# Will this change to a Trainium2 kernel pass its check?

The kernel runs 3 model parts in a row (gemma270, modernb, openelm) on the 8 cores of one Trainium2 chip. It is written with Tile and Bass and kept as a source tree under src/, which a build step joins into one file. The check builds it, runs it in the instruction-level simulator with the race detector on, and compares the outputs with a reference. The source before the change passes.

## The change

~~~diff
--- a/src/common/matmul.py
+++ b/src/common/matmul.py
@@ -1,9 +1,10 @@
 def chain(core, out, pairs, start=True, stop=True):
     last = len(pairs) - 1
     for i, (lhsT, rhs) in enumerate(pairs):
-        core.nc.tensor.matmul(out, lhsT, rhs, start=start and i == 0, stop=stop and i == last)
+        done = core.nc.tensor.matmul(out, lhsT, rhs, start=start and i == 0, stop=stop and i == last)
+    return done
 def project(core, out, weight, cols, act, tiles):
-    chain(core, out, [(weight[:, k, cols], act[:, k, :]) for k in range(tiles)])
+    return chain(core, out, [(weight[:, k, cols], act[:, k, :]) for k in range(tiles)])
 def cols(i, n=128):
     return slice(i * n, (i + 1) * n)
 
--- a/src/common/order.py
+++ b/src/common/order.py
@@ -1,3 +1,4 @@
+from contextlib import ExitStack, contextmanager
 from concourse import mybir
 def ins_of(x):
     return getattr(x, "ins", x)
@@ -5,4 +6,10 @@
     info = mybir.DependencyInfo(mybir.DependencyClass.NoSync, mybir.DependencyReason.DATA)
     for e in earlier:
         core.tc.add_manual_dep(ins_of(later), ins_of(e).name, info, reason="order set by hand")
+@contextmanager
+def behind(core, *earlier):
+    with ExitStack() as stack:
+        for e in earlier:
+            stack.enter_context(core.tc.issue_after(ins_of(e)))
+        yield
 
--- a/src/common/rope.py
+++ b/src/common/rope.py
@@ -24,5 +24,6 @@
         v.tensor_tensor(b[:, :, e, :], x[:, :, 1 - e, :], s[:, e, :].unsqueeze(1).to_broadcast(shape), ALU.mult)
     for e in range(2):
         split = lambda t: t[:, :, e, :].rearrange("p h (b q) -> p h b q", q=32)
-        v.tensor_tensor(rows(e), split(a), split(b), ALU.add)
+        done = v.tensor_tensor(rows(e), split(a), split(b), ALU.add)
+    return done
 
--- a/src/common/softmax.py
+++ b/src/common/softmax.py
@@ -32,7 +32,7 @@
     return inv
 def scaled_identity(core, inv, rows):
     d = core.tmp("diag", [P, P], BF16, 3)
-    core.nc.vector.tensor_scalar(d[0:rows, 0:rows], core.tile("ident")[0:rows, 0:rows], inv[0:rows, 0:1], None, ALU.mult)
+    core.nc.gpsimd.tensor_scalar(d[0:rows, 0:rows], core.tile("ident")[0:rows, 0:rows], inv[0:rows, 0:1], 1.0, ALU.mult, ALU.mult)
     return d
 def spread_inverse(core, ps, diag):
     out = core.tmp("inverse", [P, P], F32)
--- a/src/gemma270/attend.py
+++ b/src/gemma270/attend.py
@@ -3,6 +3,7 @@
 from src.common.hw import ALU, BF16, P
 from src.common.matmul import chain
 from src.gemma270.config import A, B
+from src.gemma270.qkv import row_scales
 BANK_KEYS = 512
 def key_tile(j):
     return (A, j) if j < A.key_tiles else (B, j - A.key_tiles)
@@ -36,7 +37,7 @@
         ps = view(core.arena.bank(g.turn_banks[core.turns % 2], [512], BF16), 4, P)
         for j in range(size):
             nc.tensor.transpose(ps[:, j, :], p[:, (first + j) * P : (first + j + 1) * P], core.tile("ident")[:])
-        copy = nc.vector.tensor_copy if core.turns % 2 else nc.scalar.copy
+        copy = nc.vector.tensor_copy if core.turns % 3 == 2 else nc.scalar.copy
         copy(pt[:, first : first + size, :], ps[:, 0:size, :])
         core.turns += 1
     ps = view(core.arena.bank(g.mix_bank, [256]), 2, P)
@@ -52,6 +53,7 @@
     for e in range(2):
         nc.vector.tensor_tensor(out[:, e], rows(ps[:, e, :]), rows(inverse), ALU.mult)
 def attend(core, i, g):
+    row_scales(core, i, g)
     core.turns = core.scores = 0
     waiting = None
     rq = core.tile(f"g{i}.rq{g.tag}")
--- a/src/gemma270/ffn.py
+++ b/src/gemma270/ffn.py
@@ -9,7 +9,8 @@
     def down(f):
         for o in range(DIM_TILES):
             start, stop = f == 0 and o == 0, f == HIDDEN_TILES - 1
-            nc.tensor.matmul(acc[:, o, :], w[f"{s}w_down{f // 4}"][:, f % 4, cols(o)], hid[:, f, :], start=start, stop=stop, skip_group_check=True)
+            done = nc.tensor.matmul(acc[:, o, :], w[f"{s}w_down{f // 4}"][:, f % 4, cols(o)], hid[:, f, :], start=start, stop=stop, skip_group_check=True)
+        return done
     step = g.hidden_step
     for j, first in enumerate(range(0, HIDDEN_TILES, step)):
         ps = core.arena.bank(HIDDEN_BANKS[j % 2], [step * 2 * n])[:, 0 : step * 2 * n].rearrange("p (f j n) -> p f j n", f=step, j=2)
@@ -24,6 +25,6 @@
             if f >= 0:
                 down(f)
     for f in range(HIDDEN_TILES - step, HIDDEN_TILES):
-        down(f)
-    return acc, sums
+        done = down(f)
+    return acc, sums, done
 
--- a/src/gemma270/output.py
+++ b/src/gemma270/output.py
@@ -1,7 +1,7 @@
 from src.common import exchange
 from src.common.arena import view
 from src.common.hw import BF16
-from src.gemma270.config import DIM_TILES, GROUPS
+from src.gemma270.config import DIM_TILES
 def finish(core, g):
     core.nc.vector.tensor_copy(core.tile("g.y")[:, :, g.cols], core.tile("g.x" + g.tag)[:])
 def send(core, g, banks):
@@ -19,9 +19,8 @@
     core.gathered[name] = whole
     with exchange.opened(core, [whole], 1) as cc:
         exchange.gather(core, cc, 0, [(whole[:, :, :], rows, "R p f -> S R p f", None)], whole)
-def store(core):
+def store(core, g):
     out = core.outs[0][:, :].rearrange("(i r s) f -> r i (s f)", r=8, s=2)
-    for g in GROUPS:
-        part = out[:, g.first // 2 : (g.first + g.size) // 2, :]
-        core.nc.sync.dma_start(out=part, in_=core.gathered["y0" + g.tag][:, :, :])
+    part = out[:, g.first // 2 : (g.first + g.size) // 2, :]
+    core.nc.sync.dma_start(out=part, in_=core.gathered["y0" + g.tag][:, :, :])
 
--- a/src/gemma270/plan.py
+++ b/src/gemma270/plan.py
@@ -28,8 +28,8 @@
                 Buf(s + "k" + t, [2, m], BF16, s + "pre" + t, s + "att" + t),
                 Buf(s + "v" + t, [256], BF16, s + "pre" + t, s + "att" + t, parts=m),
                 Buf(s + "q" + t, [2, g.blocks, 4, 32], BF16, s + "pre" + t, s + "att" + t),
-                Buf(s + "qsq" + t, [2, g.blocks, 4, 32], BF16, s + "pre" + t, s + "pre" + t),
-                Buf(s + "rq" + t, [g.blocks], F32, s + "pre" + t, s + "att" + t),
+                Buf(s + "qsq" + t, [2, g.blocks, 4, 32], BF16, s + "pre" + t, s + "att" + t),
+                Buf(s + "rq" + t, [g.blocks], F32, s + "att" + t, s + "att" + t),
                 Buf(s + "keys" + t, [8, 2, m], BF16, s + "pre" + t, s + "attB"),
                 Buf(s + "vals" + t, [g.key_tiles, 256], BF16, s + "pre" + t, s + "attB"),
                 Buf(s + "mix" + t, [2, 4, m], BF16, s + "att" + t, s + "out" + t),
--- a/src/gemma270/qkv.py
+++ b/src/gemma270/qkv.py
@@ -31,12 +31,16 @@
         ps = core.arena.bank(QUERY_BANKS[j], [heads * 2 * n])[:, 0 : heads * 2 * n].rearrange("p (h e n) -> p h e n", h=heads, e=2)
         for a in range(heads):
             for e in range(2):
-                project(core, ps[:, a, e, :], core.stream[s + "w_q"], cols(2 * (first + a) + e), h, DIM_TILES)
+                done = project(core, ps[:, a, e, :], core.stream[s + "w_q"], cols(2 * (first + a) + e), h, DIM_TILES)
         part = slice(first, first + heads)
         rows = lambda t, e: t[:, e, :, part, :].rearrange("p b h q -> p h b q")
         for e in range(2):
             core.nc.scalar.activation(rows(sq, e), ps[:, :, e, :].rearrange("p h (b q) -> p h b q", q=32), ACT.Square)
-        rope.turn_queries(core, lambda e: rows(q, e), ps, c, sn, heads, n)
+        turned = rope.turn_queries(core, lambda e: rows(q, e), ps, c, sn, heads, n)
+    return done, turned
+def row_scales(core, i, g):
+    s = f"g{i}."
+    sq = core.tile(s + "qsq" + g.tag)
     sums = core.arena.bank(g.sum_bank, [g.blocks])
     for b in range(g.blocks):
         flat = lambda e: sq[:, e, b].rearrange("p h q -> p (h q)")
@@ -54,5 +58,5 @@
         exchange.gather(core, cc, 0, [(all_keys[:].rearrange("p r e n -> p r (e n)"), flat, "R p f -> S p R f", None)], all_keys)
         values(core, i, g, h)
         exchange.gather(core, cc, 1, [(all_vals[:], core.tile(s + "v" + g.tag)[:], "R (j i) e -> S (R i) j e", dict(i=16))], all_vals)
-        queries(core, i, g, h)
+        return queries(core, i, g, h)
 
--- a/src/schedule.py
+++ b/src/schedule.py
@@ -1,6 +1,7 @@
 from src.common import consts, core as core_module
 from src.common.arena import Arena, Buf
 from src.common.hw import BF16, F32
+from src.common.order import behind
 from src.common.stream import Stream
 from src.gemma270 import attend as g_attend, config as g_config, ffn as g_ffn, load as g_load, output as g_output, plan as g_plan, project as g_project, qkv as g_qkv
 from src.gemma270.config import A, B
@@ -53,34 +54,41 @@
     m_load.to_columns(core)
     m_load.mask(core)
 def gemma(core):
-    keys, vals = o_plan.cache(core)
+    keys, _ = o_plan.cache(core)
+    first, rest = g_plan.weights(core.ins, 0)[4:6], g_plan.weights(core.ins, 0)[6:]
     g_qkv.tables(core, 0)
-    g_qkv.qkv(core, 0, A)
+    _, turned = g_qkv.qkv(core, 0, A)
+    core.stream.run(first)
     core.stream.hold(core.tile("g0.keysA"), core.tile("g0.valsA"))
-    core.stream.run([*g_plan.weights(core.ins, 0)[4:], *g_plan.weights(core.ins, 1), keys, *m_plan.weights(core.ins)])
-    g_load.mask(core)
-    g_qkv.qkv(core, 0, B)
-    late(core)
-    out_b = None
+    core.stream.run([*rest, *g_plan.weights(core.ins, 1), keys, *m_plan.weights(core.ins)])
+    with behind(core, turned):
+        g_load.mask(core)
+    last = g_qkv.qkv(core, 0, B)
+    with behind(core, *last):
+        late(core)
+    ffn_b = None
     for i in range(2):
-        g_attend.attend(core, i, A)
+        with behind(core, *([ffn_b[2]] if i else [])):
+            g_attend.attend(core, i, A)
         g_project.project_out(core, i, A)
         if i:
-            g_project.add_normed(core, B, *out_b, g_config.G_M2 + 5 * (i - 1))
+            g_project.add_normed(core, B, *ffn_b[:2], g_config.G_M2 + 5 * (i - 1))
             g_qkv.qkv(core, i, B)
-        out_a = g_ffn.ffn(core, i, A)
-        g_attend.attend(core, i, B)
-        g_project.add_normed(core, A, *out_a, g_config.G_M2 + 5 * i)
+        ffn_a = g_ffn.ffn(core, i, A)
+        with behind(core, ffn_a[2]):
+            g_attend.attend(core, i, B)
+        g_project.add_normed(core, A, *ffn_a[:2], g_config.G_M2 + 5 * i)
         if i == 0:
             g_qkv.tables(core, 1)
             g_qkv.qkv(core, 1, A)
         else:
             g_output.finish(core, A)
         g_project.project_out(core, i, B)
-        out_b = g_ffn.ffn(core, i, B)
-    g_project.add_normed(core, B, *out_b, g_config.G_M2 + 5)
+        ffn_b = g_ffn.ffn(core, i, B)
+    g_project.add_normed(core, B, *ffn_b[:2], g_config.G_M2 + 5)
     g_output.finish(core, B)
     g_output.send(core, A, (4, 5))
+    g_output.store(core, A)
 def run(tc, stack, ins, outs):
     arena = Arena(tc, stack, buffers(), STAGES)
     scratch = stack.enter_context(tc.sbuf_pool(name="scratch", bufs=2))
@@ -90,8 +98,10 @@
     gemma(core)
     o_cache.key_columns(core)
     m_qkv.qkv(core)
+    weights = o_plan.weights(core.ins)
+    core.stream.run([*o_plan.cache(core)[1:], *weights[:3]])
     core.stream.hold(core.tile("m.keys"), core.tile("m.vals"))
-    core.stream.run([*o_plan.cache(core)[1:], *o_plan.weights(core.ins)])
+    core.stream.run(weights[3:])
     m_attend.attend(core)
     g_output.send(core, B, (0, 1))
     m_project.project_out(core)
@@ -103,7 +113,7 @@
     o_qkv.place(core)
     o_attend.attend(core)
     o_project.project_out(core)
-    g_output.store(core)
+    g_output.store(core, B)
     m_output.store(core)
     o_ffn.ffn(core)
     o_output.finish(core)
~~~

## Review

Nothing has been printed yet apart from the change, which moves stream runs, adds issue_after ordering, moves row_scales into attend and moves a store of the gathered rows. What does src/schedule.py set as order and buffers around these lines?

~~~text
$ cat -n src/schedule.py | sed -n '1,80p'
1	from src.common import consts, core as core_module
2	from src.common.arena import Arena, Buf
3	from src.common.hw import BF16, F32
4	from src.common.stream import Stream
5	from src.gemma270 import attend as g_attend, config as g_config, ffn as g_ffn, load as g_load, output as g_output, plan as g_plan, project as g_project, qkv as g_qkv
6	from src.gemma270.config import A, B
7	from src.modernb import attend as m_attend, config as m_config, ffn as m_ffn, load as m_load, output as m_output, plan as m_plan, project as m_project, qkv as m_qkv
8	from src.openelm import attend as o_attend, cache as o_cache, config as o_config, ffn as o_ffn, output as o_output, plan as o_plan, project as o_project, qkv as o_qkv
9	STAGES = ["load"] + g_plan.STAGES[:2] + ["late"] + g_plan.STAGES[2:]
10	STAGES += ["o.cache", "m.qkv", "m.att", "m.out", "m.ffn", "o.qkv", "o.att", "o.out", "o.ffn", "end"]
11	def buffers():
12	    shared = [
13	        Buf("tables", [132], F32, "load", "late"),
14	        Buf("gain_rows", [128], BF16, "load", "load", parts=18),
15	        Buf("gain_rows2", [128], BF16, "load", "late", parts=70),
16	        Buf("gains", [88], F32, "load", "end"),
17	        Buf("ident", [128], BF16, "load", "end"),
18	        Buf("ones", [128], BF16, "load", "end"),
19	        Buf("head_ones", [128], BF16, "load", "end"),
20	        Buf("turn", [128], BF16, "late", "end"),
21	        Buf("owner", [4], BF16, "late", "end"),
22	        Buf("where", [2], F32, "load", "late"),
23	        Buf("eps", [8], F32, "load", "end"),
24	    ]
25	    return shared + g_plan.buffers() + m_plan.buffers() + o_plan.buffers()
26	def scale_gains(core, parts):
27	    g = core.tile("gains")
28	    for first, count, scale, shift in parts:
29	        consts.affine(core, g[:, first : first + count], g[:, first : first + count], scale, shift)
30	def begin(core):
31	    core.act.want("Exp")
32	    consts.make(core)
33	    x, turn = g_load.loads(core)
34	    gains = core.tile("gain_rows")
35	    for place, src in consts.gain_pieces(0, g_config.early_gains(core.ins)):
36	        core.nc.scalar.dma_start(out=gains[place], in_=src)
37	    consts.where(core)
38	    weights = g_plan.weights(core.ins, 0)
39	    core.stream.run([x, weights[0], turn, *weights[1:4], *late_loads(core)])
40	    g_load.x_to_columns(core)
41	    consts.gain_columns(core, gains, 0, 18)
42	    root = 640.0**0.5
43	    scale_gains(core, [(g_config.G_A, 10, root, root), (g_config.G_KN, 4, 16.0, 0.0)])
44	    g_load.turns_to_columns(core)
45	def late_loads(core):
46	    rows = g_config.late_gains(core.ins) + m_config.gain_rows(core.ins) + o_config.gain_rows(core.ins)
47	    return [(core.tile("gain_rows2"), consts.gain_pieces(18, rows)), m_load.loads(core), consts.table_load(core)]
48	def late(core):
49	    consts.gain_columns(core, core.tile("gain_rows2"), 18, 88)
50	    root = 640.0**0.5
51	    scale_gains(core, [(g_config.G_A2, 30, root, root), (m_config.G_A, 24, 768.0**0.5, 0.0), (o_config.G_M, 12, 1536.0**0.5, 0.0), (o_config.G_KN, 1, 8.0, 0.0)])
52	    consts.unpack_tables(core)
53	    m_load.to_columns(core)
54	    m_load.mask(core)
55	def gemma(core):
56	    keys, vals = o_plan.cache(core)
57	    g_qkv.tables(core, 0)
58	    g_qkv.qkv(core, 0, A)
59	    core.stream.hold(core.tile("g0.keysA"), core.tile("g0.valsA"))
60	    core.stream.run([*g_plan.weights(core.ins, 0)[4:], *g_plan.weights(core.ins, 1), keys, *m_plan.weights(core.ins)])
61	    g_load.mask(core)
62	    g_qkv.qkv(core, 0, B)
63	    late(core)
64	    out_b = None
65	    for i in range(2):
66	        g_attend.attend(core, i, A)
67	        g_project.project_out(core, i, A)
68	        if i:
69	            g_project.add_normed(core, B, *out_b, g_config.G_M2 + 5 * (i - 1))
70	            g_qkv.qkv(core, i, B)
71	        out_a = g_ffn.ffn(core, i, A)
72	        g_attend.attend(core, i, B)
73	        g_project.add_normed(core, A, *out_a, g_config.G_M2 + 5 * i)
74	        if i == 0:
75	            g_qkv.tables(core, 1)
76	            g_qkv.qkv(core, 1, A)
77	        else:
78	            g_output.finish(core, A)
79	        g_project.project_out(core, i, B)
80	        out_b = g_ffn.ffn(core, i, B)
~~~

The lines show the old order: hold on g0.keysA and g0.valsA at line 59 before one run, late after qkv B, no issue_after anywhere. Which file and lines of lib/ hold the definition of issue_after?

~~~text
$ grep -rnE issue_after lib/concourse
(library or docs, not printed)
~~~

The grep pointed to lib/concourse/tile.py lines 1707 to 1723 and 1825 for issue_after. What does the code near line 1825 queue, and which instructions receive the dependency?

~~~text
$ cat -n lib/concourse/tile.py | sed -n '1764,1835p'
(library or docs, not printed)
~~~

Lines 1817 to 1826 add an issue-order edge to the instructions traced in the block on the engine of the named one, save those that Tile has recorded with a collective's ready signals. What does the stream itself do on run and hold in src/common/stream.py, the file named by the import at line 4 of src/schedule.py?

~~~text
$ cat -n src/common/stream.py | sed -n '1,60p'
1	from concourse import mybir
2	RING = 6
3	class Stream:
4	    def __init__(self, core):
5	        self.core = core
6	        self.tiles = {}
7	        self.sems = [core.tc.alloc_semaphore(f"load{i}") for i in range(RING)]
8	        self.count = 0
9	        self.held = []
10	    def into(self, tile, pieces):
11	        nc = self.core.nc
12	        sem = self.sems[self.count % RING]
13	        self.count += 1
14	        with self.core.tc.tile_critical(name=f"load{self.count}", done={(sem, 16 * len(pieces)): [tile]}):
15	            if self.held:
16	                nc.sync.keepalive_nop([nc.sync.lower_ap(t[:]) for t in self.held])
17	                self.held = []
18	            for place, src in pieces:
19	                nc.sync.dma_start(out=tile[place], in_=src).then_inc(sem, 16)
20	    def load(self, name, source, shape, parts=128):
21	        t = self.core.arena.chunk(name, shape, parts=parts)
22	        self.into(t, source if isinstance(source, list) else [((slice(0, parts),), source)])
23	        self.tiles[name] = t
24	    def run(self, loads):
25	        with self.core.tc.manual_schedule(engines={mybir.EngineType.SP}):
26	            for x in loads:
27	                self.into(*x) if len(x) == 2 else self.load(*x)
28	    def hold(self, *tiles):
29	        self.held += tiles
30	    def __getitem__(self, name):
31	        return self.tiles[name]
32	def rows_of(ap, tiles):
33	    return ap.rearrange("(k p) n -> p k n", k=tiles)
~~~

Stream.run wraps the loads in manual_schedule on SP, each load takes one of RING = 6 semaphores by count, and hold adds a keepalive_nop to the next load. How does Arena place Bufs, chunks and banks in src/common/arena.py?

~~~text
$ cat -n src/common/arena.py | sed -n '1,75p'
1	from src.common.hw import BANK_BYTES, BANK_F32, BF16, F32, P, width
2	SBUF_BYTES = 207 * 1024
3	SCRATCH_BYTES = 29 * 1024
4	class Buf:
5	    def __init__(self, name, shape, dtype, first, last, parts=P):
6	        self.name, self.shape, self.dtype, self.first, self.last, self.parts = name, list(shape), dtype, first, last, parts
7	        size = width(dtype)
8	        for n in shape:
9	            size *= n
10	        self.bytes = -(-size // 32) * 32
11	        self.offset = None
12	def lay_out(bufs, stages):
13	    order = {s: i for i, s in enumerate(stages)}
14	    top, done = 0, []
15	    for b in sorted(bufs, key=lambda b: -b.bytes):
16	        lo, hi = order[b.first], order[b.last]
17	        assert lo <= hi, b.name
18	        near = sorted((d for d in done if order[d.first] <= hi and order[d.last] >= lo), key=lambda d: d.offset)
19	        at = 0
20	        for d in near:
21	            if at + b.bytes <= d.offset:
22	                break
23	            at = max(at, d.offset + d.bytes)
24	        b.offset = at
25	        done.append(b)
26	        top = max(top, at + b.bytes)
27	    return top
28	class Arena:
29	    def __init__(self, tc, stack, bufs, stages):
30	        self.bufs = {b.name: b for b in bufs}
31	        assert len(self.bufs) == len(bufs)
32	        self.fixed = lay_out(bufs, stages)
33	        self.ring_bytes = (SBUF_BYTES - SCRATCH_BYTES - self.fixed) // 64 * 64
34	        print("bytes: fixed", self.fixed, "ring", self.ring_bytes)
35	        assert self.ring_bytes > 0
36	        self.sbuf = stack.enter_context(tc.sbuf_pool(name="arena", bufs=1))
37	        self.psum = stack.enter_context(tc.psum_pool(name="banks", bufs=1))
38	        self.at = 0
39	        self.count = 0
40	        self.tiles = {}
41	    def tile(self, name):
42	        if name not in self.tiles:
43	            b = self.bufs[name]
44	            self.tiles[name] = self.sbuf.tile([b.parts, *b.shape], b.dtype, name=f"a_{b.name}", tag=f"a_{b.name}", offset=b.offset)
45	        return self.tiles[name]
46	    def chunk(self, name, shape, dtype=BF16, parts=P):
47	        size = width(dtype)
48	        for n in shape:
49	            size *= n
50	        size = -(-size // 64) * 64
51	        if self.at + size > self.ring_bytes:
52	            self.at = 0
53	        at, self.at = self.at, self.at + size
54	        return self.sbuf.tile([parts, *shape], dtype, name=f"w_{name}", tag=f"w_{name}", offset=self.fixed + at)
55	    def bank(self, first, shape, dtype=F32, parts=P):
56	        size = width(dtype)
57	        for n in shape:
58	            size *= n
59	        banks = -(-size // BANK_BYTES)
60	        assert first + banks <= 8
61	        self.count += 1
62	        whole = self.psum.tile([P, banks * BANK_F32 * 4 // width(dtype)], dtype, name=f"b{first}_{self.count}", tag=f"b{first}_{self.count}", offset=first * BANK_BYTES)
63	        return whole
64	def view(tile, *dims, parts=P, start=0):
65	    n = 1
66	    for d in dims:
67	        n *= d
68	    flat = tile[0:parts, start : start + n]
69	    if len(dims) == 1:
70	        return flat
71	    names = "abcd"[: len(dims)]
72	    return flat.rearrange(f"p ({' '.join(names)}) -> p {' '.join(names)}", **dict(zip(names, dims)))
~~~

lay_out in arena.py places Bufs first-fit by stage interval, and chunks rotate in the remaining ring, so the longer qsq interval may alter ring_bytes. Hazards named: qsq and rq sharing bytes; chunk waits around the moved holds; issue_after cycles; bank reuse by row_scales. What stages and sizes does src/gemma270/plan.py give?

~~~text
$ cat -n src/gemma270/plan.py | sed -n '1,70p'
1	from src.common.arena import Buf
2	from src.common.hw import BF16, F32, I32
3	from src.common.stream import rows_of
4	from src.gemma270.config import DIM_TILES, GROUPS, HIDDEN_TILES, LAYERS, TOKENS
5	STAGES = ["g0.preA", "g0.preB", "g0.attA", "g0.outA", "g0.ffnA", "g0.attB", "g0.postA", "g1.preA", "g0.outB", "g0.ffnB"]
6	STAGES += ["g1.attA", "g1.outA", "g1.preB", "g1.ffnA", "g1.attB", "g1.postA", "g1.outB", "g1.ffnB", "g1.postB"]
7	def buffers():
8	    n = TOKENS
9	    b = [
10	        Buf("g.x_rows", [2, 640], BF16, "load", "load", parts=80),
11	        Buf("g.turn_rows", [2, 2, 128], BF16, "load", "load", parts=80),
12	        Buf("g.cos", [n], F32, "load", "g1.preA"),
13	        Buf("g.sin", [n], F32, "load", "g1.preA"),
14	        Buf("g.key_pos", [256], I32, "g0.preB", "g0.preB"),
15	        Buf("g.mask", [256], BF16, "g0.preB", "g1.attB"),
16	        Buf("g.y", [DIM_TILES, n], BF16, "g1.postA", "m.out"),
17	    ]
18	    for g in GROUPS:
19	        b.append(Buf("g.x" + g.tag, [DIM_TILES, g.size], F32, "load", "g1.post" + g.tag))
20	        b.append(Buf("g.y_rows" + g.tag, [2, 640], BF16, "g1.postA", "m.out", parts=g.size // 2))
21	    for i in range(LAYERS):
22	        for kind in ("qc", "qs", "kc", "ks"):
23	            b.append(Buf(f"g{i}.{kind}", [2, n], F32, f"g{i}.preA" if i == 0 else "g0.ffnA", f"g{i}.preB"))
24	        for g in GROUPS:
25	            s, t, m = f"g{i}.", g.tag, g.size
26	            b += [
27	                Buf(s + "h" + t, [DIM_TILES, m], BF16, s + "pre" + t, s + "pre" + t),
28	                Buf(s + "k" + t, [2, m], BF16, s + "pre" + t, s + "att" + t),
29	                Buf(s + "v" + t, [256], BF16, s + "pre" + t, s + "att" + t, parts=m),
30	                Buf(s + "q" + t, [2, g.blocks, 4, 32], BF16, s + "pre" + t, s + "att" + t),
31	                Buf(s + "qsq" + t, [2, g.blocks, 4, 32], BF16, s + "pre" + t, s + "pre" + t),
32	                Buf(s + "rq" + t, [g.blocks], F32, s + "pre" + t, s + "att" + t),
33	                Buf(s + "keys" + t, [8, 2, m], BF16, s + "pre" + t, s + "attB"),
34	                Buf(s + "vals" + t, [g.key_tiles, 256], BF16, s + "pre" + t, s + "attB"),
35	                Buf(s + "mix" + t, [2, 4, m], BF16, s + "att" + t, s + "out" + t),
36	                Buf(s + "h2" + t, [DIM_TILES, m], BF16, s + "out" + t, s + "ffn" + t),
37	                Buf(s + "hid" + t, [HIDDEN_TILES, m], BF16, s + "ffn" + t, s + "ffn" + t),
38	            ]
39	    return b
40	def weights(ins, i):
41	    w = lambda name: ins[f"gemma270_{name}"][i]
42	    s = f"g{i}."
43	    loads = [
44	        (s + "w_k", rows_of(w("w_k"), 5), [5, 256]),
45	        (s + "w_v", rows_of(w("w_v"), 5), [5, 256]),
46	        (s + "w_q", rows_of(w("w_q"), 5), [5, 1024]),
47	        (s + "w_o", rows_of(w("w_o"), 8), [8, 640]),
48	    ]
49	    for c in range(4):
50	        cols = slice(512 * c, 512 * c + 512)
51	        loads.append((f"{s}w_gate{c}", rows_of(w("w_gate")[:, cols], 5), [5, 512]))
52	        loads.append((f"{s}w_up{c}", rows_of(w("w_up")[:, cols], 5), [5, 512]))
53	        loads.append((f"{s}w_down{c}", rows_of(w("w_down")[cols, :], 4), [4, 640]))
54	    return loads
~~~

Plan lines 31 to 34 end qsq at pre and keep rq from pre to att, and weights[4:6] are the w_gate0 and w_up0 chunks at lines 49 to 52. In which order does src/gemma270/qkv.py trace keys, values and queries, and where does it use QUERY_BANKS and sum_bank?

~~~text
$ cat -n src/gemma270/qkv.py | sed -n '1,60p'
1	from src.common import exchange, norms, rope
2	from src.common.arena import view
3	from src.common.hw import ACT
4	from src.common.matmul import chain, cols, project
5	from src.gemma270.config import DIM, DIM_TILES, EPS, G_A, G_KN, G_QN, HEAD, KEY_BANK, QUERY_BANKS, VALUE_BANK
6	def tables(core, i):
7	    s = f"g{i}."
8	    cos, sin = core.tile("g.cos"), core.tile("g.sin")
9	    for kind, first in (("k", G_KN), ("q", G_QN)):
10	        lo, hi = core.gain(first + 2 * i), core.gain(first + 2 * i + 1)
11	        rope.pair_tables(core, core.tile(f"{s}{kind}c"), core.tile(f"{s}{kind}s"), cos[:], sin[:], lo, hi)
12	def keys(core, i, g, h):
13	    s, n = f"g{i}.", g.size
14	    ps = view(core.arena.bank(KEY_BANK, [2 * n]), 2, n)
15	    for e in range(2):
16	        project(core, ps[:, e, :], core.stream[s + "w_k"], cols(e), h, DIM_TILES)
17	    r = norms.rms(core, core.arena.bank(g.sum_bank, [n]), ps, 2, n, HEAD, EPS)
18	    c, sn = (core.tile(f"{s}k{x}")[:, :, g.cols] for x in "cs")
19	    rope.turn_key(core, core.tile(s + "k" + g.tag), ps, c, sn, r, n)
20	def values(core, i, g, h):
21	    s, n = f"g{i}.", g.size
22	    ps = core.arena.bank(VALUE_BANK, [256])
23	    chain(core, ps[0:n, 0:256], [(h[:, d, :], core.stream[s + "w_v"][:, d, :]) for d in range(DIM_TILES)])
24	    core.nc.scalar.copy(core.tile(s + "v" + g.tag)[:], ps[0:n, 0:256])
25	def queries(core, i, g, h):
26	    s, n = f"g{i}.", g.size
27	    q, sq = core.tile(s + "q" + g.tag), core.tile(s + "qsq" + g.tag)
28	    heads = 512 // (2 * n)
29	    c, sn = (core.tile(f"{s}q{x}")[:, :, g.cols] for x in "cs")
30	    for j, first in enumerate(range(0, 4, heads)):
31	        ps = core.arena.bank(QUERY_BANKS[j], [heads * 2 * n])[:, 0 : heads * 2 * n].rearrange("p (h e n) -> p h e n", h=heads, e=2)
32	        for a in range(heads):
33	            for e in range(2):
34	                project(core, ps[:, a, e, :], core.stream[s + "w_q"], cols(2 * (first + a) + e), h, DIM_TILES)
35	        part = slice(first, first + heads)
36	        rows = lambda t, e: t[:, e, :, part, :].rearrange("p b h q -> p h b q")
37	        for e in range(2):
38	            core.nc.scalar.activation(rows(sq, e), ps[:, :, e, :].rearrange("p h (b q) -> p h b q", q=32), ACT.Square)
39	        rope.turn_queries(core, lambda e: rows(q, e), ps, c, sn, heads, n)
40	    sums = core.arena.bank(g.sum_bank, [g.blocks])
41	    for b in range(g.blocks):
42	        flat = lambda e: sq[:, e, b].rearrange("p h q -> p (h q)")
43	        chain(core, sums[:, b : b + 1], [(flat(e), core.tile("ones")[:, 0:1]) for e in range(2)])
44	    norms.rstd(core, sums[:, 0 : g.blocks], HEAD, EPS, out=core.tile(s + "rq" + g.tag))
45	def qkv(core, i, g):
46	    s, n = f"g{i}.", g.size
47	    x, h = core.tile("g.x" + g.tag), core.tile(s + "h" + g.tag)
48	    all_keys, all_vals = core.tile(s + "keys" + g.tag), core.tile(s + "vals" + g.tag)
49	    with exchange.opened(core, [all_keys, all_vals], 2) as cc:
50	        r = norms.rms(core, core.arena.bank(g.sum_bank, [n]), x[:], DIM_TILES, n, DIM, EPS)
51	        norms.scale_columns(core, h, x, lambda t: core.gain(G_A + 5 * i + t), r, DIM_TILES)
52	        keys(core, i, g, h)
53	        flat = core.tile(s + "k" + g.tag)[:].rearrange("p e n -> p (e n)")
54	        exchange.gather(core, cc, 0, [(all_keys[:].rearrange("p r e n -> p r (e n)"), flat, "R p f -> S p R f", None)], all_keys)
55	        values(core, i, g, h)
56	        exchange.gather(core, cc, 1, [(all_vals[:], core.tile(s + "v" + g.tag)[:], "R (j i) e -> S (R i) j e", dict(i=16))], all_vals)
57	        queries(core, i, g, h)
~~~

qkv lines 49 to 57 trace keys, their gather, values, their gather, then queries, whose sums use g.sum_bank at line 40; row_scales moves that bank use into attend, which except for group A of layer 0 stands between an ffn and its add_normed. Which banks does src/gemma270/config.py give sum_bank, acc, scores, turn and mix?

~~~text
$ cat -n src/gemma270/config.py | sed -n '1,60p'
1	LAYERS = 2
2	DIM_TILES = 5
3	DIM = 640
4	HEADS = 4
5	HEAD = 256
6	HIDDEN_TILES = 16
7	EPS = 1e-6
8	TOKENS = 160
9	class Group:
10	    def __init__(self, tag, first, size, hidden_step, **banks):
11	        self.tag, self.first, self.size = tag, first, size
12	        self.cols = slice(first, first + size)
13	        self.blocks = size // 32
14	        self.first_block = first // 32
15	        self.key_tiles = size // 16
16	        self.hidden_step = hidden_step
17	        self.score_banks, self.turn_banks, self.mix_bank = banks["scores"], banks["turn"], banks["mix"]
18	        self.out_bank, self.sum_bank = banks["out"], banks["sums"]
19	A = Group("A", 0, 64, 4, scores=(4, 5), turn=(0, 7), mix=6, out=3, sums=3)
20	B = Group("B", 64, 96, 2, scores=(4, 5, 6, 7), turn=(0, 1), mix=2, out=2, sums=1)
21	GROUPS = (A, B)
22	HIDDEN_BANKS = (0, 1)
23	KEY_BANK, VALUE_BANK, QUERY_BANKS = 4, 5, (6, 7)
24	G_A, G_QN, G_KN, G_A2, G_M, G_M2 = 0, 10, 14, 18, 28, 38
25	def gain_row(ins, name, first, count):
26	    return ins[f"gemma270_{name}"].rearrange("l (k p) -> (l k) p", p=128), first, count, 1
27	def early_gains(ins):
28	    return [gain_row(ins, *x) for x in (("g_a", G_A, 10), ("g_kn", G_KN, 4), ("g_qn", G_QN, 4))]
29	def late_gains(ins):
30	    return [gain_row(ins, *x) for x in (("g_a2", G_A2, 10), ("g_m", G_M, 10), ("g_m2", G_M2, 10))]
~~~

config lines 19 and 20 give A sums in bank 3, B sums in bank 1, and A turn banks 0 and 7. Which banks hold the acc and sums that src/gemma270/ffn.py returns for add_normed?

~~~text
$ cat -n src/gemma270/ffn.py | sed -n '1,35p'
1	from src.common.hw import ACT, ALU, BF16, P
2	from src.common.matmul import cols, project
3	from src.gemma270.config import DIM_TILES, HIDDEN_BANKS, HIDDEN_TILES
4	from src.gemma270.project import output_bank
5	def ffn(core, i, g):
6	    nc, s, w, n = core.nc, f"g{i}.", core.stream, g.size
7	    h, hid = core.tile(s + "h2" + g.tag), core.tile(s + "hid" + g.tag)
8	    acc, sums = output_bank(core, g)
9	    def down(f):
10	        for o in range(DIM_TILES):
11	            start, stop = f == 0 and o == 0, f == HIDDEN_TILES - 1
12	            nc.tensor.matmul(acc[:, o, :], w[f"{s}w_down{f // 4}"][:, f % 4, cols(o)], hid[:, f, :], start=start, stop=stop, skip_group_check=True)
13	    step = g.hidden_step
14	    for j, first in enumerate(range(0, HIDDEN_TILES, step)):
15	        ps = core.arena.bank(HIDDEN_BANKS[j % 2], [step * 2 * n])[:, 0 : step * 2 * n].rearrange("p (f j n) -> p f j n", f=step, j=2)
16	        for f in range(step):
17	            c, at = (first + f) // 4, cols((first + f) % 4)
18	            project(core, ps[:, f, 0, :], w[f"{s}w_gate{c}"], at, h, DIM_TILES)
19	            project(core, ps[:, f, 1, :], w[f"{s}w_up{c}"], at, h, DIM_TILES)
20	        a = core.tmp("act", [P, step, n], BF16, 2)
21	        core.act(a[:], ps[:, :, 0, :], ACT.Gelu_apprx_tanh)
22	        nc.vector.tensor_tensor(hid[:, first : first + step, :], a[:], ps[:, :, 1, :], ALU.mult)
23	        for f in range(first - step, first):
24	            if f >= 0:
25	                down(f)
26	    for f in range(HIDDEN_TILES - step, HIDDEN_TILES):
27	        down(f)
28	    return acc, sums
~~~

Which readers in src/gemma270/project.py use acc and sums, and which banks does project_out take between ffn and add_normed?

~~~text
$ cat -n src/gemma270/project.py | sed -n '1,40p'
1	from src.common import norms
2	from src.common.arena import view
3	from src.common.hw import ALU, F32, P
4	from src.common.matmul import chain, cols
5	from src.gemma270.config import DIM, DIM_TILES, EPS, G_A2, G_M
6	def output_bank(core, g):
7	    n = g.size
8	    bank = core.arena.bank(g.out_bank, [DIM_TILES * n])
9	    own = g.sum_bank == g.out_bank
10	    return view(bank, DIM_TILES, n), bank[:, DIM_TILES * n : (DIM_TILES + 1) * n] if own else None
11	def add_normed(core, g, ps, sums, first_gain):
12	    n, x, v = g.size, core.tile("g.x" + g.tag), core.nc.vector
13	    sums = core.arena.bank(g.sum_bank, [n]) if sums is None else sums
14	    r = norms.rms(core, sums, ps, DIM_TILES, n, DIM, EPS)
15	    z = core.tmp("work_a", [P, DIM_TILES, n], F32)
16	    v.tensor_tensor(z[:], ps, r[:].unsqueeze(1).to_broadcast([P, DIM_TILES, n]), ALU.mult)
17	    for k in range(DIM_TILES):
18	        v.scalar_tensor_tensor(x[:, k, :], z[:, k, :], core.gain(first_gain + k), x[:, k, :], ALU.mult, ALU.add)
19	def project_out(core, i, g):
20	    s, n = f"g{i}.", g.size
21	    m, w = core.tile(s + "mix" + g.tag), core.stream[s + "w_o"]
22	    ps, sums = output_bank(core, g)
23	    for o in range(DIM_TILES):
24	        chain(core, ps[:, o, :], [(w[:, 2 * a + e, cols(o)], m[:, e, a, :]) for a in range(4) for e in range(2)])
25	    add_normed(core, g, ps, sums, G_A2 + 5 * i)
26	    x = core.tile("g.x" + g.tag)
27	    r = norms.rms(core, core.arena.bank(g.sum_bank, [n]), x[:], DIM_TILES, n, DIM, EPS)
28	    norms.scale_columns(core, core.tile(s + "h2" + g.tag), x, lambda t: core.gain(G_M + 5 * i + t), r, DIM_TILES)
~~~

What does attend in src/gemma270/attend.py allocate after row_scales, where is rq read, and on which engines do the scores, turns and mix steps run?

~~~text
$ cat -n src/gemma270/attend.py | sed -n '1,80p'
1	from src.common import softmax
2	from src.common.arena import view
3	from src.common.hw import ALU, BF16, P
4	from src.common.matmul import chain
5	from src.gemma270.config import A, B
6	BANK_KEYS = 512
7	def key_tile(j):
8	    return (A, j) if j < A.key_tiles else (B, j - A.key_tiles)
9	def scores(core, i, g, b):
10	    s = f"g{i}."
11	    q = core.tile(s + "q" + g.tag)[:, :, b - g.first_block]
12	    n = 256 * (b + 1)
13	    out = []
14	    for first in range(0, n, BANK_KEYS):
15	        size = min(BANK_KEYS, n - first)
16	        masked = first + size == n
17	        owner, j = key_tile(first // P)
18	        keys = core.tile(s + "keys" + owner.tag)
19	        pick = lambda e: keys[:, :, e, 16 * j : 16 * j + size // 8].rearrange("p r (j i) -> p j r i", i=16)
20	        ps = core.arena.bank(g.score_banks[core.scores % len(g.score_banks)], [size])
21	        core.scores += 1
22	        for e in range(2):
23	            core.nc.tensor.matmul(ps[:, 0:size], q[:, e].rearrange("p h q -> p (h q)"), pick(e), start=e == 0, stop=e == 1 and not masked)
24	        if masked:
25	            core.nc.tensor.matmul(ps[:, size - 256 : size], core.tile("ident")[:], core.tile("g.mask")[:], start=False, stop=True)
26	        out.append(ps[:, 0:size])
27	    return out
28	def mix(core, i, g, b, p, diag):
29	    nc, s = core.nc, f"g{i}."
30	    tiles = 2 * (b + 1)
31	    inverse = softmax.spread_inverse(core, core.arena.bank(g.turn_banks[core.turns % 2], [P]), diag)
32	    core.turns += 1
33	    pt = core.tmp("turned", [P, 10, P], BF16)
34	    for first in range(0, tiles, 4):
35	        size = min(4, tiles - first)
36	        ps = view(core.arena.bank(g.turn_banks[core.turns % 2], [512], BF16), 4, P)
37	        for j in range(size):
38	            nc.tensor.transpose(ps[:, j, :], p[:, (first + j) * P : (first + j + 1) * P], core.tile("ident")[:])
39	        copy = nc.vector.tensor_copy if core.turns % 2 else nc.scalar.copy
40	        copy(pt[:, first : first + size, :], ps[:, 0:size, :])
41	        core.turns += 1
42	    ps = view(core.arena.bank(g.mix_bank, [256]), 2, P)
43	    for e in range(2):
44	        pairs = []
45	        for j in range(tiles):
46	            owner, t = key_tile(j)
47	            pairs.append((core.tile(s + "vals" + owner.tag)[:, t, e * P : (e + 1) * P], pt[:, j, :]))
48	        chain(core, ps[:, e, :], pairs)
49	    first = 32 * (b - g.first_block)
50	    out = core.tile(s + "mix" + g.tag)[:, :, :, first : first + 32]
51	    rows = lambda t: t.rearrange("p (h q) -> p h q", h=4)
52	    for e in range(2):
53	        nc.vector.tensor_tensor(out[:, e], rows(ps[:, e, :]), rows(inverse), ALU.mult)
54	def attend(core, i, g):
55	    core.turns = core.scores = 0
56	    waiting = None
57	    rq = core.tile(f"g{i}.rq{g.tag}")
58	    for b in range(g.first_block, g.first_block + g.blocks):
59	        parts = scores(core, i, g, b)
60	        p = core.tmp("probs", [P, 1280], BF16)
61	        outs = [p[:, BANK_KEYS * c : BANK_KEYS * c + x.shape[1]] for c, x in enumerate(parts)]
62	        inv = softmax.exponentials(core, outs, parts, rq[:, b - g.first_block : b - g.first_block + 1])
63	        diag = softmax.scaled_identity(core, inv, P)
64	        if waiting:
65	            mix(core, i, g, *waiting)
66	        waiting = (b, p, diag)
67	    mix(core, i, g, *waiting)
~~~

Which chunk sizes does src/openelm/plan.py give for cache and weights, since the change splits these loads at weights[:3] around the hold of m.keys and m.vals?

~~~text
$ cat -n src/openelm/plan.py | sed -n '1,65p'
1	from src.common import tokens
2	from src.common.arena import Buf
3	from src.common.hw import BF16, F32
4	from src.common.stream import rows_of
5	from src.openelm.config import ALL_SEQS, COUPLES, DIM_TILES, PAST, ROWS, SEQS
6	def buffers():
7	    return [
8	        Buf("o.keys", [COUPLES, PAST + 1], BF16, "o.cache", "o.att"),
9	        Buf("o.x", [6, SEQS], F32, "o.qkv", "o.out"),
10	        Buf("o.h", [DIM_TILES, SEQS], BF16, "o.qkv", "o.qkv"),
11	        Buf("o.qk", [8, SEQS], BF16, "o.qkv", "o.att"),
12	        Buf("o.q", [COUPLES * ROWS], BF16, "o.qkv", "o.att"),
13	        Buf("o.v", [256], BF16, "o.qkv", "o.att", parts=SEQS),
14	        Buf("o.p", [PAST + 1], BF16, "o.att", "o.att", parts=ROWS),
15	        Buf("o.pt", [8, ROWS], BF16, "o.att", "o.att", parts=120),
16	        Buf("o.pt_new", [ROWS], BF16, "o.att", "o.att", parts=SEQS),
17	        Buf("o.mix_x", [4, SEQS], BF16, "o.att", "o.out"),
18	        Buf("o.mix_y", [4, SEQS], BF16, "o.att", "o.out", parts=64),
19	        Buf("o.x2", [DIM_TILES * SEQS], F32, "o.out", "o.ffn"),
20	        Buf("o.h2", [DIM_TILES * SEQS], BF16, "o.out", "o.ffn"),
21	        Buf("o.x2_all", [8, DIM_TILES * SEQS], F32, "o.out", "end"),
22	        Buf("o.h2_all", [8, DIM_TILES * SEQS], BF16, "o.out", "o.ffn"),
23	        Buf("o.hid", [4, ALL_SEQS], BF16, "o.ffn", "o.ffn"),
24	        Buf("o.part", [DIM_TILES * ALL_SEQS], BF16, "o.ffn", "end"),
25	        Buf("o.parts", [8, DIM_TILES * ALL_SEQS], BF16, "o.ffn", "end"),
26	        Buf("o.y", [DIM_TILES, ALL_SEQS], BF16, "end", "end"),
27	        Buf("o.y_rows", [1536], BF16, "end", "end", parts=ALL_SEQS),
28	    ]
29	def cache(core):
30	    loads = []
31	    for n in ("k_past", "v_past"):
32	        own = tokens.own(core, core.ins[f"openelm_{n}"].rearrange("(c r) k (p j) e -> r p c k j e", r=8, j=8))
33	        low, high = slice(0, 64), slice(64, 128)
34	        rows = slice(0, 120)
35	        pieces = [((rows, c, slice(0, 8), half), own[:, c, k]) for c in range(3) for k, half in ((0, low), (1, high))]
36	        pieces += [((rows, n, slice(0, 8), half), own[:, c, 2]) for c, n, half in ((0, 3, low), (1, 3, high), (2, 4, low))]
37	        loads.append((f"o.{n}", pieces, [5, 8, 128], 120))
38	    return loads
39	def weights(ins):
40	    w = lambda name: ins[f"openelm_{name}"][:, :]
41	    heads = w("w_o").rearrange("(k g e) n -> k e g n", k=3, g=4)
42	    down = w("w_down")
43	    low, high = slice(0, 64), slice(64, 128)
44	    return [
45	        ("o.w_q", rows_of(w("w_q"), 12), [12, 768]),
46	        ("o.w_k", rows_of(w("w_k"), 12), [12, 192]),
47	        ("o.w_v", rows_of(w("w_v"), 12), [12, 192]),
48	        ("o.w_ox", [((low,), heads[0]), ((high,), heads[1])], [4, 1536]),
49	        ("o.w_oy", [((low,), heads[2])], [4, 1536]),
50	        ("o.w_gate", rows_of(w("w_gate"), 12), [12, 448]),
51	        ("o.w_up", rows_of(w("w_up"), 12), [12, 448]),
52	        ("o.w_down", [((slice(0, 128), slice(0, 3)), rows_of(down[0:384], 3)), ((low, 3), down[384:448])], [4, 1536]),
53	    ]
~~~

The o chunks v_past, w_q, w_k, w_v total 10240+18432+4608+4608 bytes ahead of the moved hold. No hazard was found firing; which answer does the check give on the changed kernel?

## Verdict

1. row_scales moves from qkv into attend, which except for group A of layer 0 comes after an ffn. qsq now lasts to att and rq begins there, matching lay_out's stages, so their bytes stay reserved.
2. During attend B, A's acc and sums wait in bank 3 (config 19, project 10); B uses banks 4 to 7, 0, 1, 2 and sums 1. During attend A of layer 1, B's acc waits in bank 2; A uses 4, 5, 0, 7, 6 and sums 3. Nothing live is overwritten.
3. No cycle is seen.
4. Holds move later, load order is unchanged. w_gate0 and w_up0 end at 35840 in the ring. Before the m.keys hold stand 10240+18432+4608+4608 bytes. The exact ring size was not printed, so this risk weighs most and stays partly open.

Forecast: passes.

## The check

~~~text
tile_stack_gemma270_modernb_openelm.py: 41 modules, 1340 lines
Relative error of output 0 in the simulator: 5.320e-03
Relative error of output 1 in the simulator: 6.143e-03
Relative error of output 2 in the simulator: 6.526e-03
1 passed
~~~

## What the pass rests on

The check passes with relative errors of 5.320e-03, 6.143e-03 and 6.526e-03. Safety likely rests on the longer qsq interval in plan.py: by lay_out's sizes, ending at pre puts g0.qsqB at 10240 to 11776, inside g0.hidA at 10240 to 12288. Does the kernel then fail, and with which message?

The qsq Buf lasts to att so that lay_out gives its bytes to no other Buf whose stages overlap those from pre to att, where row_scales reads it. Ending at pre, g0.qsqB and g0.hidA overlap by the worked first-fit. Then hidA likely waits for the release of qsqB, which row_scales' matmuls in attend B give, while issue_after queues those matmuls behind ffn A's last down matmul, which reads hidA. That is a cycle of a tile slot and the PE order, so Tile's scheduler should refuse the kernel at the build.

~~~diff
--- a/src/gemma270/plan.py
+++ b/src/gemma270/plan.py
@@ -28,7 +28,7 @@
                 Buf(s + "k" + t, [2, m], BF16, s + "pre" + t, s + "att" + t),
                 Buf(s + "v" + t, [256], BF16, s + "pre" + t, s + "att" + t, parts=m),
                 Buf(s + "q" + t, [2, g.blocks, 4, 32], BF16, s + "pre" + t, s + "att" + t),
-                Buf(s + "qsq" + t, [2, g.blocks, 4, 32], BF16, s + "pre" + t, s + "att" + t),
+                Buf(s + "qsq" + t, [2, g.blocks, 4, 32], BF16, s + "pre" + t, s + "pre" + t),
                 Buf(s + "rq" + t, [g.blocks], F32, s + "att" + t, s + "att" + t),
                 Buf(s + "keys" + t, [8, 2, m], BF16, s + "pre" + t, s + "attB"),
                 Buf(s + "vals" + t, [g.key_tiles, 256], BF16, s + "pre" + t, s + "attB"),
~~~

Likely a deadlock at the build: Tile's scheduler should report instructions or a tile slot waiting, with g0.hidA, or another tile on qsq's bytes, not released before row_scales runs; the simulator is likely not reached.

~~~text
tile_stack_gemma270_modernb_openelm.py: 41 modules, 1340 lines
E   concourse.bass_interp.DeadlockException: Deadlock detected!
E   Tile a_m.key_pos_702 (needed by I-705, InstIota from src/modernb/load.py:19) is waiting for a slot of tag 'a_m.key_pos' (without tag= or offset=, a tile's tag is its name) of pool 'arena' (bufs=1); live tiles on the bytes of that tag's free slots: a_g0.qsqB_621.
E   Tile w_o.v_past_3187 (needed by I-4535, InstRemoteWaitInc from src/common/stream.py:14) is waiting for a slot of tag 'w_o.v_past' (without tag= or offset=, a tile's tag is its name) of pool 'arena' (bufs=1); live tiles on the bytes of that tag's free slots: w_g1.w_down0_455, w_g1.w_gate1_460, w_g1.w_up0_450.
E   Tile w_g1.w_gate3_490 (needed by I-4480, InstRemoteWaitInc from src/common/stream.py:14) is waiting for a slot of tag 'w_g1.w_gate3' (without tag= or offset=, a tile's tag is its name) of pool 'arena' (bufs=1); live tiles on the bytes of that tag's free slots: w_g0.w_o_154.
E   Tile a_g1.keysA_1346 (needed by I-1348, InstRemoteDMABroadcastHostgenTriggerAnt from src/common/exchange.py:5) is waiting for a slot of tag 'a_g1.keysA' (without tag= or offset=, a tile's tag is its name) of pool 'arena' (bufs=1); live tiles on the bytes of that tag's free slots: a_g0.keysA_242.
E   Tile a_g1.valsA_1347 (needed by I-1348, InstRemoteDMABroadcastHostgenTriggerAnt from src/common/exchange.py:5) is waiting for a slot of tag 'a_g1.valsA' (without tag= or offset=, a tile's tag is its name) of pool 'arena' (bufs=1); live tiles on the bytes of that tag's free slots: a_g0.valsA_243.
E   If tiles on the same bytes must be live at the same time, give one of them other bytes, for example with offset= or a larger ring window.
Core 0 deadlocked waiting for tile slot a_m.key_pos_702 (space=SB, bytes=262144, tag=Some("a_m.key_pos_arena_95")) in I-705
Core 0 deadlocked waiting for tile slot w_o.v_past_3187 (space=SB, bytes=1310720, tag=Some("w_o.v_past_arena_95")) in I-4535
Core 0 deadlocked waiting for tile slot w_g1.w_gate3_490 (space=SB, bytes=655360, tag=Some("w_g1.w_gate3_arena_95")) in I-4480
Core 0 deadlocked waiting for tile slot a_g1.keysA_1346 (space=SB, bytes=262144, tag=Some("a_g1.keysA_arena_95")) in I-1348
Core 0 deadlocked waiting for tile slot a_g1.valsA_1347 (space=SB, bytes=262144, tag=Some("a_g1.valsA_arena_95")) in I-1348
(cores stuck: [0]; every core's waits and its program are in check.log)
1 failed
~~~

## Why

With the change the row sums are traced in row_scales, inside attend, so qsq is still read there. In the version that passed, its Buf in src/gemma270/plan.py ends at att, and lay_out in src/common/arena.py gives its bytes to no Buf whose stages overlap that interval. With qsq ending at pre again, the build stopped with a deadlock of Tile's scheduler: m.key_pos, needed by the iota at src/modernb/load.py:19, waited for bytes on which g0.qsqB was live. The two runs differ in that interval alone. They do not isolate the issue_after edges or the rest of the cycle, and the printed messages do not name g0.hidA.

In the versions that passed, qsq's interval covered the stage that reads it for the row sums; in the failed one it ended before.

Read before the verdict: src/schedule.py:1-80, lib/concourse/tile.py:1764-1835, src/common/stream.py:1-60, src/common/arena.py:1-75, src/gemma270/plan.py:1-70, src/gemma270/qkv.py:1-60, src/gemma270/config.py:1-60, src/gemma270/ffn.py:1-35, src/gemma270/project.py:1-40, src/gemma270/attend.py:1-80, src/openelm/plan.py:1-65.
